# Will this change to a Trainium2 kernel pass its check?

The kernel runs 3 model parts in a row (sdxl, openelm, qwen317) on the 8 cores of one Trainium2 chip. It is written with Tile and Bass and kept as a source tree under src/, which a build step joins into one file. The check builds it, runs it in the instruction-level simulator with the race detector on, and compares the outputs with a reference. The source before the change passes.

## The change

~~~diff
--- a/src/common/stream.py
+++ b/src/common/stream.py
@@ -4,8 +4,8 @@
         return [(out, src)]
     return [(out[:, m], src[:, m]) for m in range(src.shape[1])]
 RUNS = dict.fromkeys([
-    "s_wcq01", "s_wcq11", "s_wup0", "s_wup1", "s_wdown0", "o_wo0", "o_wo1", "o_wo2", "o_wgate0", "o_wgate1", "o_wup1",
-    "o_wdown0", "q_wgate1", "q_wgate2", "q_wgate3", "q_wgate4",
+    "s_wcq01", "s_wcq11", "s_wup0", "s_wup1", "o_wo1", "o_wo2", "o_wgate0", "o_wup0", "o_wup1", "q_wgate0", "q_wgate1",
+    "q_wgate2",
 ], 800)
 class Stream:
     def __init__(self, k, loads, depth=12):
--- a/src/openelm/plan.py
+++ b/src/openelm/plan.py
@@ -16,10 +16,10 @@
 WEIGHTS = [
     *[region(f"o_wq{n}", [2, 3, 768], BF16, "s_ln3", "o_qkv", "s_ffn1") for n in range(2)],
     region("o_wkv", [2, 4, 3, 192], BF16, "s_ln3", "o_qkv", "s_ffn1"),
-    *[region(f"o_wo{n}", [2, 1536], BF16, ("s_ln3", "s_red1")[n // 2], "o_wo", ("s_ffn1", "s_red1")[n > 0]) for n in range(3)],
-    *[region(f"o_wgate{c}", [2, 3, 448], BF16, "s_red1", "q_ffn") for c in range(2)],
+    *[region(f"o_wo{n}", [2, 1536], BF16, ("s_ln3", "s_red1")[n // 2], "o_wo", "s_red1") for n in range(3)],
+    *[region(f"o_wgate{c}", [2, 3, 448], BF16, "s_red1", "q_ffn", ("s_red1", "o_attn")[c]) for c in range(2)],
     *[region(f"o_wup{c}", [2, 3, 448], BF16, "o_kv", "q_ffn", "o_attn") for c in range(2)],
-    *[region(f"o_wdown{n}", [2, 1536], BF16, "o_in", "q_ffn", ("o_attn", "o_ffn0")[n]) for n in range(2)],
+    *[region(f"o_wdown{n}", [2, 1536], BF16, "o_in", "q_ffn", "o_ffn0") for n in range(2)],
 ]
 WORK = [
     *[region(f"o_rms{n}_small", [8], F32, s, s) for n, s in ((1, "o_in"), (2, "o_wo"))],
--- a/src/qwen317/plan.py
+++ b/src/qwen317/plan.py
@@ -2,7 +2,7 @@
 from src.qwen317.config import PARTS
 from src.sdxl.plan import region, use
 START = {"gate": ["o_attn"] + ["o_ffn0"] * 5, "up": ["o_ffn0"] * 3 + ["q_in"] * 3}
-LOAD = {("gate", j): "o_ffn0" if j < 3 else "q_in" if j < 5 else "q_ffn" for j in range(6)} | {("up", j): "q_ffn" for j in range(6)}
+LOAD = {("gate", j): "o_ffn0" if j < 2 else "q_in" if j < 3 else "q_ffn" for j in range(6)} | {("up", j): "q_ffn" for j in range(6)}
 REGIONS = [
     region("q_weigh", [2, 64], F32, "s_ln1", "q_in"),
     region("q_twice", [2], F32, "s_ln1", "s_ln1"),
--- a/src/schedule.py
+++ b/src/schedule.py
@@ -58,10 +58,10 @@
     at(k, "s_attn")
     selfattn.attend(k)
     k.arena.now = AT["s_ckv"]
+    x1 = oproj.begin(k)
     ckv.project(k)
     issued = k.nc.gpsimd.memset(k.tile("mark")[:], 0.0)
     k.exchange.settle(2)
-    x1 = oproj.begin(k)
     warm(k, 5)
     resume(k, "s_oproj", behind=issued)
     oproj.self_out(k, x1)
@@ -84,7 +84,7 @@
     o_load.mask(k)
     q_inputs.place(k)
     k.find_index("a")
-    warm(k, 4)
+    warm(k, 6)
     ffn.critical(k, "mm")
     resume(k, "s_red1")
     k.arena.set_banks(tr=(0, 1), mm=(2, 3, 6), bg=(4, 5), wide=(6, 3), acc=(7,), stat=(7,), warm=(7,))
--- a/src/sdxl/ckv.py
+++ b/src/sdxl/ckv.py
@@ -11,7 +11,7 @@
         k.copy("av"[quad % 2], memT[:, 4 * quad : 4 * quad + 4, :], ps[:])
 def project(k):
     nc, memT, w = k.nc, k.tile("s_memT"), k.tile("s_wckv")
-    ps = k.bank("mm", [P, 2, cfg.CK])
+    ps = k.bank("stat", [P, 2, cfg.CK])
     chain(nc, ps[:], ((memT[:, kt, :], w[:, :, kt, :]) for kt in range(cfg.SRC_KT)))
     own = k.tile("s_ckv")
     nc.vector.tensor_copy(own[:], ps[:])
~~~

## Review

The change moves load stages of weights, the order of oproj.begin and ckv.project, and a PSUM bank. What does src/schedule.py order around these stages, and which banks does each set_banks line give?

~~~text
$ cat -n src/schedule.py | sed -n '1,80p'
1	from src.common import consts, vectors
2	from src.common.arena import Arena
3	from src.common.core import Core
4	from src.common.exchange import Exchange
5	from src.common.order import Filler, warm
6	from src.common.pipeline import Sems
7	from src.common.stages import AT
8	from src.common.stream import Stream
9	from src.openelm import attn as o_attn
10	from src.openelm import ffn as o_ffn
11	from src.openelm import inputs as o_inputs
12	from src.openelm import load as o_load
13	from src.openelm import plan as o_plan
14	from src.openelm import qkv as o_qkv
15	from src.qwen317 import ffn as q_ffn
16	from src.qwen317 import inputs as q_inputs
17	from src.qwen317 import load as q_load
18	from src.qwen317 import plan as q_plan
19	from src.sdxl import ckv, crossattn, ffn, ln1, load, oproj, qkv, selfattn
20	from src.sdxl import config as cfg
21	from src.sdxl.plan import REGIONS, USES
22	LOADS = [
23	    "s_wk", "s_wv", "s_mem", "s_wq", "s_wo", "s_wckv",
24	    *[f"s_w{n}{j}{part}" for n in ("cq", "co") for part in range(2) for j in range(2)],
25	    *[f"s_w{n}{j}" for n in ("gate", "up", "down") for j in range(2)],
26	    "o_wq0", "o_wq1", "o_wkv", "o_wo0", "o_wo1", "o_wo2", *[f"o_w{n}{c}" for n in ("gate", "up", "down") for c in range(2)],
27	    *[f"q_wgate{j}" for j in range(6)], *[f"q_wup{j}" for j in range(6)], *[f"q_wdown{n}{m}" for n in range(2) for m in range(6)],
28	]
29	def at(k, stage):
30	    k.arena.now = AT[stage]
31	    k.stream.pump()
32	def resume(k, stage, early=False, behind=None):
33	    k.stream.gate([[*gate, *filter(None, [behind])] for gate in k.exchange.gates(early)])
34	    at(k, stage)
35	def sdxl(k):
36	    load.columns(k)
37	    load.x_tiles(k)
38	    consts.early(k, cfg.EPS)
39	    qkv.prepare(k)
40	    load.pad(k)
41	    k.exchange.open(sends=21, more=["s_xown"])
42	    consts.moves(k)
43	    k.stream.pump(until="s_wckv")
44	    k.stream.small("vectors", vectors.load(k) + o_load.head_gains(k))
45	    k.find_index("s")
46	    k.nc.gpsimd.tensor_copy(k.tile("s_cols32")[:], k.tile("s_cols")[:])
47	    k.arena.set_banks(tr=(0, 1, 6, 7), warm=(5,))
48	    at(k, "s_ln1")
49	    warm(k, 20)
50	    ln1.run(k)
51	    consts.sums(k)
52	    k.find_index("p")
53	    k.later = load.own_half_rows(k) + o_load.rope_inputs(k) + o_load.mask_inputs(k) + o_load.gains(k)
54	    at(k, "s_qkv")
55	    k.arena.set_banks(tr=(0, 1), mm=(2, 3, 4, 5), acc=(6, 7), stat=(7,), row=(2, 3, 4, 5), wide_row=(2, 4), warm=(6,))
56	    qkv.run(k)
57	    k.stream.gate([[k.nc.gpsimd.memset(k.tile("mark")[:], 0.0)]])
58	    at(k, "s_attn")
59	    selfattn.attend(k)
60	    k.arena.now = AT["s_ckv"]
61	    ckv.project(k)
62	    issued = k.nc.gpsimd.memset(k.tile("mark")[:], 0.0)
63	    k.exchange.settle(2)
64	    x1 = oproj.begin(k)
65	    warm(k, 5)
66	    resume(k, "s_oproj", behind=issued)
67	    oproj.self_out(k, x1)
68	    k.exchange.settle()
69	    at(k, "s_cq")
70	    crossattn.queries(k)
71	    at(k, "s_cattn")
72	    crossattn.attend(k)
73	    at(k, "s_co")
74	    oproj.cross_out(k)
75	    at(k, "s_ln3")
76	    ffn.norm_and_gather(k)
77	    resume(k, "s_ffn1")
78	    k.arena.set_banks(tr=(0, 1), mm=(4, 5, 2, 3), wide=(6,), stat=(7,), warm=(7,))
79	    ffn.keep(k, 0, ffn.begin(k, 0, "mm", more=False))
80	    y1 = ffn.begin(k, 1, "wide")
~~~

Lines 47 to 78 of src/schedule.py showed mm=(2,3,4,5), acc=(6,7), stat=(7,) and warm=(6,) for the s_ckv stage; acc and stat overlap in bank 7. What follows in the file, and where do o_ and q_ stages resume?

~~~text
$ cat -n src/schedule.py | sed -n '80,150p'
80	    y1 = ffn.begin(k, 1, "wide")
81	    for which in ("vectors", "vectors3"):
82	        vectors.turn(k, which)
83	    o_load.rope(k)
84	    o_load.mask(k)
85	    q_inputs.place(k)
86	    k.find_index("a")
87	    warm(k, 4)
88	    ffn.critical(k, "mm")
89	    resume(k, "s_red1")
90	    k.arena.set_banks(tr=(0, 1), mm=(2, 3, 6), bg=(4, 5), wide=(6, 3), acc=(7,), stat=(7,), warm=(7,))
91	    k.filler.add(ffn.background(k, 0, "bg"))
92	    k.filler.take(4)
93	    warm(k, 1)
94	    ffn.reduce(k, 1, y1)
95	    ffn.send_out(k, 1)
96	def openelm(k):
97	    k.arena.now = AT["o_in"]
98	    o_load.pad(k)
99	    k.stream.pump()
100	    ffn.store(k, 1)
101	    k.nc.gpsimd.memset(k.tile("o_V")[:, :, :, 64:65], 1.0)
102	    o_inputs.run(k)
103	    at(k, "o_qkv")
104	    o_qkv.run(k)
105	    at(k, "o_kv")
106	    o_qkv.share_kv(k)
107	    resume(k, "o_attn", early=True)
108	    o_attn.attend(k)
109	    at(k, "o_wo")
110	    o_attn.project(k)
111	    k.filler.drain()
112	    k.nc.gpsimd.memset(k.tile("s_y_all0")[:, 0, 0:1], 0.0)
113	    k.nc.gpsimd.tensor_copy(k.tile("mark")[0:1], k.tile("o_h2T_all0")[0:1, 0, 0:1])
114	    for half in range(2):
115	        ffn.send_part(k, 0, half)
116	    issued = k.nc.gpsimd.memset(k.tile("mark")[:], 0.0)
117	    resume(k, "o_ffn0", behind=issued)
118	    k.exchange.settle(2)
119	    o_ffn.critical(k, 0, "mm")
120	    k.stream.gate(k.exchange.gates())
121	    k.exchange.settle(3)
122	    ffn.reduce(k, 0)
123	    ffn.send_out(k, 0)
124	    k.filler.add(o_ffn.background(k, 1, "bg"))
125	    k.filler.take(5)
126	    y1 = o_ffn.begin(k, 0, "wide")
127	    at(k, "o_red0")
128	    o_ffn.total(k, 0, y1)
129	    at(k, "q_in")
130	    q_inputs.run(k, y1)
131	    issued = k.nc.gpsimd.memset(k.tile("mark")[:], 0.0)
132	    k.stream.gate([[issued], [issued]])
133	    k.exchange.gates()
134	    k.exchange.settle()
135	    k.filler.drain()
136	    o_ffn.send_parts(k, 1)
137	def qwen(k):
138	    at(k, "q_ffn")
139	    k.arena.set_banks(tr=(0, 1), mm=(2, 3, 6, 7), bg=(4, 5), wide=(0, 1), warm=(4,))
140	    ffn.store(k, 0)
141	    q_ffn.run(k, lambda: k.exchange.to_first("o_y_all0", k.tile("o_y0")[0:64]))
142	    y2 = q_ffn.begin(k)
143	    y1 = o_ffn.begin(k, 1, "bg")
144	    o_ffn.total(k, 1, y1)
145	    k.nc.vector.tensor_copy(k.tile("o_y1")[0:64], y1)
146	    k.exchange.to_first("o_y_all1", k.tile("o_y1")[0:64])
147	    o_ffn.store(k, 0, "s")
148	    o_ffn.store(k, 1, "a", behind=[*k.exchange.waits, *k.stream.sections])
149	    at(k, "q_out")
150	    for n in range(2):
~~~

Lines 107 to 134 of src/schedule.py showed gates at o_attn and o_ffn0 and in q_in. How does src/common/stream.py turn LOADS, RUNS and the gates into queues and semaphores?

~~~text
$ cat -n src/common/stream.py | sed -n '1,80p'
1	from src.common.order import after
2	def by_block(out, src):
3	    if len(src.shape) < 3 or src.ap[1][0] == src.shape[-1]:
4	        return [(out, src)]
5	    return [(out[:, m], src[:, m]) for m in range(src.shape[1])]
6	RUNS = dict.fromkeys([
7	    "s_wcq01", "s_wcq11", "s_wup0", "s_wup1", "s_wdown0", "o_wo0", "o_wo1", "o_wo2", "o_wgate0", "o_wgate1", "o_wup1",
8	    "o_wdown0", "q_wgate1", "q_wgate2", "q_wgate3", "q_wgate4",
9	], 800)
10	class Stream:
11	    def __init__(self, k, loads, depth=12):
12	        self.k, self.todo, self.count, self.gates = k, list(loads), 0, []
13	        self.sections = []
14	        self.sems = [k.tc.alloc_semaphore(f"stream{n}") for n in range(depth)]
15	    def gate(self, gates):
16	        self.gates = gates
17	    def start(self):
18	        name, parts = self.todo.pop(0)
19	        tile = self.k.tile(name)
20	        self.section(name, [tile], [piece for part, src in parts for piece in by_block(part(tile), src)], RUNS.get(name))
21	    def small(self, name, loads):
22	        self.section(name, [*{tile.tensor.name: tile for tile, _, _ in loads}.values()], [load[1:] for load in loads])
23	    def section(self, name, tiles, copies, run=None):
24	        k, kw, sem = self.k, {'max_dma_last_dim': run} if run else {}, self.sems[self.count % len(self.sems)]
25	        self.count += 1
26	        with k.tc.tile_critical(name=f"load_{name}", done={(sem, 16 * len(copies)): tiles}) as section:
27	            for out, src in copies:
28	                k.nc.sync.dma_start(out=out, in_=src, **kw).then_inc(sem, 16)
29	        self.sections = [*self.sections[1 - len(self.sems) :], section]
30	        for inst in self.gates[0] if self.gates else ():
31	            after(k.tc, section, inst.ins, "the stream pauses for an exchange")
32	        self.gates = self.gates[-1:]
33	    def pump(self, until=None):
34	        k = self.k
35	        while self.todo and k.arena.regions[self.todo[0][0]].load <= k.arena.now:
36	            name = self.todo[0][0]
37	            self.start()
38	            if name == until:
39	                break
~~~

Lines 33 to 39 of src/common/stream.py showed that pump stops at the first name whose load stage lies ahead, and line 24 cycles twelve semaphores. How does src/common/arena.py place regions, use load, and hand out PSUM banks?

~~~text
$ cat -n src/common/arena.py | sed -n '1,80p'
1	from concourse import mybir
2	from src.common.stages import ORDER
3	SBUF_BYTES = 191 * 1024
4	BANKS = 8
5	BANK_BYTES = 2048
6	SIZES = {mybir.dt.float32: 4, mybir.dt.bfloat16: 2}
7	class Region:
8	    def __init__(self, name, shape, dtype, first, last, load=None):
9	        self.name, self.shape, self.dtype, self.first, self.last, self.offset = name, shape, dtype, first, last, None
10	        self.load = first if load is None else load
11	        size = SIZES[dtype]
12	        for n in shape[1:]:
13	            size *= n
14	        self.bytes = -(-size // 32) * 32
15	    def meets(self, other):
16	        return self.first <= other.last and other.first <= self.last
17	class Use:
18	    def __init__(self, name, buffer, shape, first, last, at=0):
19	        self.name, self.buffer, self.shape, self.first, self.last, self.at, self.size = name, buffer, shape, first, last, at, 1
20	        for n in shape:
21	            self.size *= n
22	    def view(self, tile):
23	        dims = "abcd"[: len(self.shape)]
24	        sizes = dict(zip(dims, self.shape))
25	        return tile[:, self.at : self.at + self.size].rearrange(f"p ({' '.join(dims)}) -> p {' '.join(dims)}", **sizes)
26	    def meets(self, other):
27	        apart = self.at >= other.at + other.size or other.at >= self.at + self.size
28	        return self.buffer == other.buffer and not apart and self.first <= other.last and other.first <= self.last
29	WEIGHTS = [(1, 1), (1, 0.5), (0.5, 0.5), (2, 1), (1, 2), (0, 1), (1, 0), (0.25, 0.5), (0.5, 1)]
30	def pack(regions, capacity=SBUF_BYTES):
31	    for n, (a, b) in enumerate(WEIGHTS):
32	        try:
33	            return place(sorted(regions, key=lambda r: -(r.bytes**a) * (r.last - r.first + 1) ** b), capacity)
34	        except MemoryError as e:
35	            if n == len(WEIGHTS) - 1:
36	                raise e
37	def place(regions, capacity):
38	    placed = []
39	    for r in regions:
40	        busy = sorted((o.offset, o.offset + o.bytes) for o in placed if o.meets(r))
41	        at = 0
42	        for lo, hi in busy:
43	            if at + r.bytes <= lo:
44	                break
45	            at = max(at, hi)
46	        if at + r.bytes > capacity:
47	            raise MemoryError(f"no room for {r.name} ({r.bytes} bytes, stages {r.first} to {r.last}) at {at}")
48	        r.offset = at
49	        placed.append(r)
50	    return {r.name: r for r in regions}
51	class Arena:
52	    def __init__(self, sbuf, psum, regions, uses):
53	        self.sbuf, self.psum, self.regions, self.now, self.serial = sbuf, psum, pack(regions), 0, 0
54	        self.banks, self.turn, self.uses = {}, {}, {u.name: u for u in uses}
55	        for u in uses:
56	            for other in uses:
57	                assert u is other or not u.meets(other), f"{u.name} and {other.name} meet in {u.buffer}"
58	    def check(self, name):
59	        r = self.uses[name] if name in self.uses else self.regions[name]
60	        assert r.first <= self.now <= r.last, f"{name} is planned for {ORDER[r.first]} to {ORDER[r.last]}, not {ORDER[self.now]}"
61	    def tile(self, name):
62	        r = self.regions[name]
63	        return self.sbuf.tile(list(r.shape), r.dtype, name=name, offset=r.offset)
64	    def set_banks(self, **groups):
65	        self.banks, self.turn = groups, dict.fromkeys(groups, 0)
66	    def bank(self, group, shape, dtype=mybir.dt.float32):
67	        choice = self.banks[group]
68	        first = choice[self.turn[group] % len(choice)]
69	        self.turn[group] += 1
70	        self.serial += 1
71	        return self.psum.tile(list(shape), dtype, name=f"{group}_{self.serial}", offset=first * BANK_BYTES)
~~~

Lines 15 and 40 of src/common/arena.py keep regions apart by first and last stage, and the load field is read in line 35 of src/common/stream.py. Which regions, stages and load points does src/openelm/plan.py give?

~~~text
$ cat -n src/openelm/plan.py | sed -n '1,70p'
1	from src.common.core import BF16, F32
2	from src.sdxl.plan import region, use
3	SMALL = [
4	    region("o_cs_in", [64], BF16, "start", "s_ffn1"),
5	    region("o_cs32", [64], F32, "s_ffn1", "s_ffn1"),
6	    region("o_g_in", [2, 64], BF16, "start", "s_ffn1"),
7	    region("o_gains", [2, 64], F32, "s_ffn1", "s_ffn1"),
8	    region("o_rope", [2, 4, 64], F32, "s_ffn1", "o_kv"),
9	    region("o_qtok", [1], F32, "start", "s_ffn1"),
10	    region("o_ktok", [256], F32, "s_ffn1", "s_ffn1"),
11	    region("o_mask", [256], BF16, "s_ffn1", "o_attn"),
12	    region("o_row_g_a", [384], BF16, "start", "o_in"),
13	    region("o_row_g_m", [384], BF16, "start", "o_wo"),
14	    region("o_pick", [2, 64], F32, "start", "q_ffn"),
15	]
16	WEIGHTS = [
17	    *[region(f"o_wq{n}", [2, 3, 768], BF16, "s_ln3", "o_qkv", "s_ffn1") for n in range(2)],
18	    region("o_wkv", [2, 4, 3, 192], BF16, "s_ln3", "o_qkv", "s_ffn1"),
19	    *[region(f"o_wo{n}", [2, 1536], BF16, ("s_ln3", "s_red1")[n // 2], "o_wo", ("s_ffn1", "s_red1")[n > 0]) for n in range(3)],
20	    *[region(f"o_wgate{c}", [2, 3, 448], BF16, "s_red1", "q_ffn") for c in range(2)],
21	    *[region(f"o_wup{c}", [2, 3, 448], BF16, "o_kv", "q_ffn", "o_attn") for c in range(2)],
22	    *[region(f"o_wdown{n}", [2, 1536], BF16, "o_in", "q_ffn", ("o_attn", "o_ffn0")[n]) for n in range(2)],
23	]
24	WORK = [
25	    *[region(f"o_rms{n}_small", [8], F32, s, s) for n, s in ((1, "o_in"), (2, "o_wo"))],
26	    *[region(f"o_rms{n}_sq", [384], BF16, s, s) for n, s in ((1, "o_in"), (2, "o_wo"))],
27	    region("o_h1", [384], BF16, "o_in", "o_in"),
28	    region("o_h1T", [3, 128], BF16, "o_in", "o_qkv"),
29	    region("o_sq", [4, 64], F32, "o_qkv", "o_kv"),
30	    region("o_qk_small", [16], F32, "o_qkv", "o_kv"),
31	    *[region(f"o_{n}", [4, 64], F32, "o_qkv", "o_kv") for n in ("xr", "t1", "t2")],
32	    region("o_qkv", [5, 64], BF16, "o_qkv", "o_kv"),
33	    region("o_QT", [12, 32], BF16, "o_kv", "o_attn"),
34	    region("o_kvT", [128], BF16, "o_kv", "o_wo"),
35	    region("o_V", [2, 3, 65], BF16, "o_in", "o_attn"),
36	    region("o_vT", [3, 256], BF16, "o_attn", "o_attn"),
37	    *[region(f"o_p{n}", [256], BF16, "o_attn", "o_attn") for n in range(3)],
38	    region("o_small", [8], F32, "o_kv", "o_attn"),
39	    region("o_pT", [6, 128], BF16, "o_attn", "o_attn"),
40	    region("o_mix", [3, 64], BF16, "o_attn", "o_wo"),
41	    region("o_mixT", [6, 32], BF16, "o_wo", "o_wo"),
42	    region("o_h2", [384], BF16, "o_wo", "o_wo"),
43	    *[region(f"o_h2T{half}", [12, 16], BF16, "o_wo", "o_red0") for half in range(2)],
44	    region("o_x1", [384], F32, "o_wo", "q_ffn"),
45	    *[region(f"o_act{n}", [128], BF16, "o_ffn0", "q_ffn") for n in range(4)],
46	    region("o_hid0", [4, 128], BF16, "o_ffn0", "o_ffn0"),
47	    region("o_hid1", [4, 128], BF16, "o_ffn0", "q_ffn"),
48	    region("o_part0", [4, 384], BF16, "o_ffn0", "o_red0"),
49	    region("o_part1", [4, 384], BF16, "o_ffn0", "q_out"),
50	    region("o_y0", [384], BF16, "o_red0", "q_out"),
51	    region("o_y1", [384], BF16, "q_ffn", "end"),
52	]
53	REGIONS = SMALL + WEIGHTS + WORK
54	USES = [
55	    use("o_kvT_all", "x_d", [8, 96], "s_red1", "o_attn"),
56	    *[use(f"o_h2T_all{half}", "x_e", [8, 192], "s_red1", ("o_ffn0", "q_in")[half], 1536 * half) for half in range(2)],
57	    use("o_part_all0", "x_a", [8, 384], "o_in", "o_red0"),
58	    use("o_part_all1", "x_d", [8, 384], "o_wo", "q_ffn"),
59	    use("o_y_all0", "x_g", [8, 384], "q_in", "end"),
60	    use("o_y_all1", "x_e", [8, 384], "q_ffn", "end"),
61	]
~~~

The o_ regions in src/openelm/plan.py keep their first and last stages under the change, so the edits of this file move no offset. What do gates, settle and the sends of src/common/exchange.py count and wait for?

~~~text
$ cat -n src/common/exchange.py | sed -n '1,80p'
1	from concourse import mybir
2	from concourse.replica_groups import get_cc_xor_peer_info
3	from src.common.core import CORES
4	GROUPS = [list(range(CORES))]
5	PIECES = {"s_kv_peer": 2, "s_op_all": 2, "s_part_all1": 2, "s_part_all0": 2, "q_part_all": 2, "q_y_all": 2}
6	class Exchange:
7	    def __init__(self, k):
8	        self.k, self.block, self.cc, self.sems, self.flying, self.sent, self.arrivals = k, None, None, {}, [], {}, []
9	        self.waits = []
10	    def open(self, sends, more=()):
11	        uses = self.k.arena.uses.values()
12	        names = [f"{u.name}:{n}" if n else u.name for u in uses for n in range(PIECES.get(u.name, 1))] + [*more]
13	        tiles = [self.k.tile(n) for n in dict.fromkeys([*(u.buffer for u in uses), *more])]
14	        self.block = self.k.tc.collective(replica_groups=GROUPS, shared_outs=[t[:] for t in tiles], sems=len(names) + sends)
15	        self.cc = self.block.__enter__()
16	        self.sems, self.local = dict(zip(names, self.cc.sems)), list(self.cc.sems[len(names) :])
17	    def settle(self, count=None):
18	        now, self.flying = (self.flying, []) if count is None else (self.flying[:count], self.flying[count:])
19	        for local, inc, srcs in now:
20	            for src in srcs:
21	                name = next(n for n, t in self.k.tiles.items() if t.tensor.name == src.tensor.name)
22	                assert self.k.arena.regions[name].last >= self.k.arena.now, f"{name} is gone, its packets may not be"
23	            self.sent[local] = self.cc.wait_inc(local, inc, acquire_for_writing=srcs, block_collective=True)
24	            self.waits.append(self.sent[local].ins)
25	    def gates(self, early=False):
26	        waits, self.arrivals = self.arrivals, []
27	        sent = [self.sent.get(local, arrival) for local, arrival in waits]
28	        return sent, sent if early else [arrival for _, arrival in waits]
29	    def close(self):
30	        self.settle()
31	        assert not self.local, f"{len(self.local)} sends less than planned"
32	        self.block.__exit__(None, None, None)
33	    def _broadcast(self, name, src, dst, critical, **form):
34	        dst, local = self.k.tile(name)[:] if dst is None else dst, self.local.pop()
35	        inc = self.cc.remote_dma_broadcast_einops(dst, src, remote_sem=self.sems[name], local_sem=local, **form)
36	        self._announce(name, inc, local, self.k.nc.gpsimd.remote_dma_broadcast_local_sem_inc, [src], dst, critical)
37	    def _announce(self, name, inc, local, local_inc, srcs, dst, critical=True):
38	        self.flying.append((local, local_inc, srcs))
39	        arrival = self.cc.wait_inc(self.sems[name], inc, acquire=[dst])
40	        self.waits.append(arrival.ins)
41	        if critical:
42	            self.arrivals.append((local, arrival))
43	    def gather(self, name, src, pattern, dst=None, critical=True):
44	        self._broadcast(name, src, dst, critical, repeat=pattern)
45	    def scatter(self, name, src, pattern, dst=None, critical=True):
46	        self._broadcast(name, src, dst, critical, rearrange=pattern)
47	    def swap(self, pieces):
48	        local = [self.local.pop() for _ in pieces]
49	        for arm in self.k.tc.SwitchCoreId([mybir.EngineType.Pool], n=128):
50	            peer = get_cc_xor_peer_info(arm.logical, 1)
51	            engines = bin(peer.peer_dma_mask).count("1")
52	            for (name, _, _, ends), sem in zip(pieces, local):
53	                dst, src = ends(arm.logical % CORES)
54	                self.cc.remote_dma(dst, src, remote_sem=self.sems[name], local_sem=sem, pid=peer.peer_pid, routing_id=peer.peer_routing_id, dma_engine_mask=peer.peer_dma_mask)
55	        for (name, dst, srcs, _), sem in zip(pieces, local):
56	            self._announce(name, engines, sem, engines, srcs, dst, False)
57	    def to_first(self, name, src=None, rows=None):
58	        dst, sem = self.k.tile(name.split(":")[0])[rows or slice(0, src.shape[0])], self.sems[name]
59	        src, own = dst[:, 0, :] if src is None else src, src is None
60	        for arm in self.k.tc.SwitchCoreId([mybir.EngineType.Pool], n=128):
61	            rank = arm.logical % CORES
62	            if rank:
63	                peer = get_cc_xor_peer_info(arm.logical, rank)
64	                self.cc.remote_dma(dst[:, rank, :], src, remote_sem=sem, pid=peer.peer_pid, routing_id=peer.peer_routing_id, dma_engine_mask=peer.peer_dma_mask)
65	            else:
66	                peers = [get_cc_xor_peer_info(arm.logical + r, r) for r in range(1, CORES)]
67	                if not own:
68	                    self.k.nc.gpsimd.tensor_copy(dst[:, 0, :], src)
69	                self.cc.wait_inc(sem, sum(bin(p.peer_dma_mask).count("1") for p in peers), acquire=[dst])
~~~

Lines 17 to 24 of src/common/exchange.py showed that settle(2) takes the two oldest flying sends and line 22 asserts their tiles are still planned. Now oproj.begin comes before it. What does oproj.begin read, write and borrow from the banks?

~~~text
$ cat -n src/sdxl/oproj.py | sed -n '1,38p'
1	from src.common.core import P
2	from src.common.linear import chain
3	from src.common.norms import layer_norm_pair
4	from src.common.order import warm
5	from src.common.rows import affine, halves, project, strides, turned
6	from src.common.vectors import column, turn
7	from src.sdxl import config as cfg
8	def row_banks(k):
9	    return [k.bank("row", [P, 320])[:] for _ in range(2)]
10	def begin(k):
11	    outs, x = row_banks(k), k.tile("s_xown")
12	    own = lambda n, j: x[0:64, j * cfg.SPLIT : (j + 1) * cfg.SPLIT]
13	    project(k, outs, [0], lambda n: k.tile("regroup")[0:64, :], own, cfg.SPLIT, bias="sdxl_b_o", more="first")
14	    return outs
15	def self_out(k, outs):
16	    nc, got, place, x1 = k.nc, k.tile("s_op_all"), k.tile("s_own_rows"), k.tile("s_x1")
17	    for c, out in enumerate(outs):
18	        chain(nc, out, ((place[:, r % 2, c, :], got[:, r, :]) for r in range(8)), first=False)
19	    h2, h2T = k.tile("s_h2"), k.tile("s_h2T")
20	    layer_norm_pair(k, halves(h2), outs, cfg.EPS, "s_ln2", lambda: (turn(k, "vectors5"), warm(k, 1)), lambda: warm(k, 6), True)
21	    for out, ps in zip(halves(x1), outs):
22	        nc.scalar.copy(out, ps)
23	    view, tmp = (lambda t: t[:].rearrange("p m (j i) -> p m j i", j=2)), k.tile("s_ln2_t")
24	    wide = lambda column: column.rearrange("p (m j) -> p m j", j=2).unsqueeze(3).to_broadcast([P, 5, 2, 64])
25	    gain, bias = (wide(column(k, f"sdxl_{n}_c", "vectors5")) for n in "gb")
26	    for lo, hi in ((0, 2), (2, 5)):
27	        ps, part = turned(k, strides(h2, 5)[lo:hi]), slice(lo, hi)
28	        affine(k, view(h2T)[:, part], view(ps), gain[:, part], bias[:, part], view(tmp)[:, part])
29	def square(k, name, j, m):
30	    part = int(m > 1)
31	    return k.tile(f"s_w{name}{j}{part}")[:, m - 2 * part, :]
32	def cross_out(k):
33	    mT, outs = k.tile("s_mixcT"), row_banks(k)
34	    weight = lambda n, j: square(k, "co", *n)[:, j * cfg.SPLIT : (j + 1) * cfg.SPLIT]
35	    project(k, outs, ORDER, lambda n: mT[:, n[1], 64 * n[0] : 64 * n[0] + 64], weight, cfg.SPLIT, bias="sdxl_b_co")
36	    for out, ps, x in zip(halves(k.tile("s_x2")), outs, halves(k.tile("s_x1"))):
37	        k.nc.vector.tensor_add(out, ps, x)
38	ORDER = [(j, m) for m in range(5) for j in range(2)]
~~~

The hazards named so far are bank 7 shared by stat and acc, the move of oproj.begin, and the load stages against their semaphores and gates. What does src/sdxl/ckv.py take and send besides the bank, and how does it read it?

~~~text
$ cat -n src/sdxl/ckv.py | sed -n '1,31p'
1	from src.common.core import BF16, P
2	from src.common.linear import chain
3	from src.sdxl import config as cfg
4	def prepare(k):
5	    mem, memT = k.tile("s_mem"), k.tile("s_memT")
6	    for quad in range(4):
7	        ps = k.bank("tr", [P, 4, P], BF16)
8	        for n in range(4):
9	            kt = 4 * quad + n
10	            k.nc.tensor.transpose(ps[:, n, :], mem[:, kt : kt + 16 * (P - 1) + 1 : 16], k.ident[:])
11	        k.copy("av"[quad % 2], memT[:, 4 * quad : 4 * quad + 4, :], ps[:])
12	def project(k):
13	    nc, memT, w = k.nc, k.tile("s_memT"), k.tile("s_wckv")
14	    ps = k.bank("mm", [P, 2, cfg.CK])
15	    chain(nc, ps[:], ((memT[:, kt, :], w[:, :, kt, :]) for kt in range(cfg.SRC_KT)))
16	    own = k.tile("s_ckv")
17	    nc.vector.tensor_copy(own[:], ps[:])
18	    k.exchange.gather("s_ckv_all", own[:].rearrange("p t c -> p (t c)"), "R p c -> S p R c", dst=k.tile("s_ckv_all")[:].rearrange("p r t c -> p r (t c)"), critical=False)
19	def values(k):
20	    nc, V, flat = k.nc, k.tile("s_Vc"), k.tile("s_cv")
21	    nc.vector.tensor_copy(flat[:].rearrange("p (r c) -> p r c", r=8), k.tile("s_ckv_all")[:, :, 1, :])
22	    nc.vector.tensor_copy(V[:, :, 0:64], flat[:].rearrange("p (h e) -> p h e", e=64))
23	def flatten(k):
24	    k.nc.gpsimd.memset(k.tile("s_Vc")[:, :, 64:65], 1.0)
25	    k.nc.scalar.copy(k.tile("s_ck")[:].rearrange("p (r c) -> p r c", r=8), k.tile("s_ckv_all")[:, :, 0, :])
26	    values(k)
27	def turn(k, half):
28	    ps, lo = k.bank("tr", [P, 5, P], BF16), 5 * half
29	    for t in range(5):
30	        k.nc.tensor.transpose(ps[:, t, :], k.tile("s_ck")[:, (lo + t) * P : (lo + t + 1) * P], k.ident[:])
31	    k.nc.scalar.copy(k.tile("s_kcT")[:, lo : lo + 5, :], ps[:])
~~~

Before ckv.project and oproj.begin stands selfattn.attend at line 59 of src/schedule.py. Which banks of the acc, stat, mm and row groups does src/sdxl/selfattn.py leave live, and which sends does it start?

~~~text
$ cat -n src/sdxl/selfattn.py | sed -n '1,78p'
1	from src.common import pipeline
2	from src.common.core import ACT, ALU, BF16, P, X
3	from src.common.order import warm
4	from src.sdxl.qkv import keys, values
5	PAIRS = [((0, 0), (0, 1)), ((0, 2), (0, 3)), ((0, 4), (1, 4)), ((1, 0), (1, 1)), ((1, 2), (1, 3))]
6	LAST = {2: 0, 4: 1}
7	def scores(k, n):
8	    nc, banks = k.nc, [k.bank("mm", [P, 512]) for _ in range(2)]
9	    if n > 1:
10	        warm(k, 1, ps=banks[0])
11	    for half, kv in enumerate(("s_kv", "s_kv_peer")):
12	        for s, (par, h) in zip(banks, PAIRS[n]):
13	            m, rows = h // 2, slice(h % 2 * 64, h % 2 * 64 + 64)
14	            q = k.tile("s_QT")[rows, m, par:256:2]
15	            nc.tensor.matmul(s[:, half * 256 : half * 256 + 256], q, keys(k.tile(kv))[rows, m, :], start=True, stop=True)
16	    for i, s in enumerate(banks):
17	        u = 2 * n + i
18	        nmax = k.tile("s_nmax")[:, u : u + 1]
19	        nc.vector.tensor_reduce(out=nmax, in_=s[:], axis=X, op=ALU.max, negate=True)
20	        nc.scalar.activation(k.tile(f"s_P{u % 4}")[:], s[:], ACT.Exp, bias=nmax, scale=1.0)
21	def turn(k, u):
22	    p, pT, ps = k.tile(f"s_P{u % 4}"), k.tile(f"s_PT{u % 4}"), k.bank("tr", [P, 4, P], BF16)
23	    for kt in range(4):
24	        k.nc.tensor.transpose(ps[:, kt, :], p[:, kt * P : (kt + 1) * P], k.ident[:])
25	    k.copy("va"[u % 2], pT[:], ps[:])
26	def mix(k, u, outs):
27	    par, h = PAIRS[u // 2][u % 2]
28	    pT = k.tile(f"s_PT{u % 4}")
29	    for kt in range(4):
30	        V = values(k.tile("s_kv" if kt < 2 else "s_kv_peer"))
31	        k.nc.tensor.matmul(outs[par][:, h, :], pT[:, kt, :], V[:, kt % 2, h, :], start=kt == 0, stop=kt == 3)
32	def finish(k, par, outs):
33	    r = k.tile("s_rec")[:, par * 5 : par * 5 + 5]
34	    out = k.tile("s_mix")[:, par, :].rearrange("p (h e) -> p h e", e=64)
35	    k.nc.vector.reciprocal(r, outs[par][:, :, 64])
36	    k.nc.vector.tensor_mul(out, outs[par][:, :, 0:64], r.unsqueeze(2).to_broadcast([P, 5, 64]))
37	def lines(k, par):
38	    mix, ps = k.tile("s_mix"), k.bank("tr", [P, 3, P], BF16)
39	    for kt, at in enumerate((0, 128, 192)):
40	        k.nc.tensor.transpose(ps[:, kt, :], mix[:, par, at : at + P], k.ident[:])
41	    k.nc.vector.tensor_copy(k.tile(f"s_mixT{par}")[:], ps[:])
42	def products(k, par, cs):
43	    mT, op, w = k.tile(f"s_mixT{par}"), k.tile(f"s_op{par}"), k.tile("s_wo")
44	    rhs = lambda c, kt: w[:, kt, cs[c] * 320 : (cs[c] + 1) * 320]
45	    pipeline.products(k, "mm", [mT, w], op, [op[:, c, :] for c in cs], lambda kt: mT[:, kt, :], rhs, 3, 320)
46	def send(k, par):
47	    name = ("s_op_all", "s_op_all:1")[par]
48	    dst = k.tile("s_op_all")[64 * par : 64 * par + 64, :, :]
49	    k.exchange.scatter(name, k.tile(f"s_op{par}")[:], "R (S q) j c -> S (j q) R c", dst=dst)
50	def attend(k):
51	    for load in k.later:
52	        load()
53	    outs = [k.bank("acc", [P, 5, 65]) for _ in range(2)]
54	    scores(k, 0)
55	    scores(k, 1)
56	    warm(k, 6)
57	    for n in range(len(PAIRS)):
58	        turn(k, 2 * n)
59	        turn(k, 2 * n + 1)
60	        if n + 2 < len(PAIRS):
61	            scores(k, n + 2)
62	        if n:
63	            mix(k, 2 * n - 2, outs)
64	            mix(k, 2 * n - 1, outs)
65	        if n - 1 in LAST:
66	            finish(k, LAST[n - 1], outs)
67	    lines(k, 0)
68	    mix(k, 8, outs)
69	    mix(k, 9, outs)
70	    finish(k, 1, outs)
71	    k.exchange.settle()
72	    products(k, 0, (0, 1))
73	    lines(k, 1)
74	    products(k, 0, (2, 3))
75	    send(k, 0)
76	    products(k, 1, (0, 1))
77	    products(k, 1, (2, 3))
78	    send(k, 1)
~~~

Lines 11 to 14 of src/sdxl/oproj.py showed that begin holds two row banks until self_out, and in src/sdxl/selfattn.py line 53 takes the acc banks, which finish at lines 66 and 70 reads ahead of the sends. The stages named in regions and loads are compared by number. Which order does the list of stages have, on which pump and first and last depend?

~~~text
$ cat -n src/common/stages.py | sed -n '1,5p'
1	ORDER = [
2	    "start", "s_ln1", "s_qkv", "s_attn", "s_ckv", "s_oproj", "s_cq", "s_cattn", "s_co", "s_ln3", "s_ffn1",
3	    "s_red1", "o_in", "o_qkv", "o_kv", "o_attn", "o_wo", "o_ffn0", "o_red0", "q_in", "q_ffn", "q_out", "end",
4	]
5	AT = {name: n for n, name in enumerate(ORDER)}
~~~

The load table of src/qwen317/plan.py moves gate tiles j of 2 to 4 to later stages. Which first stages and regions does the file give for the gate, up and down weights, and which load do the down weights have?

~~~text
$ cat -n src/qwen317/plan.py | sed -n '1,25p'
1	from src.common.core import BF16, F32
2	from src.qwen317.config import PARTS
3	from src.sdxl.plan import region, use
4	START = {"gate": ["o_attn"] + ["o_ffn0"] * 5, "up": ["o_ffn0"] * 3 + ["q_in"] * 3}
5	LOAD = {("gate", j): "o_ffn0" if j < 3 else "q_in" if j < 5 else "q_ffn" for j in range(6)} | {("up", j): "q_ffn" for j in range(6)}
6	REGIONS = [
7	    region("q_weigh", [2, 64], F32, "s_ln1", "q_in"),
8	    region("q_twice", [2], F32, "s_ln1", "s_ln1"),
9	    *[region(f"q_w{n}{j}", [3 if j < 5 else 1, 768], BF16, START[n][j], "q_ffn", LOAD.get((n, j))) for n in ("gate", "up") for j in range(6)],
10	    *[region(f"q_wdown{n}{m}", [hi - lo], BF16, ("q_in", "q_ffn")[n], "q_ffn", "q_ffn") for n, (lo, hi, _) in enumerate(PARTS) for m in range(6)],
11	    region("q_rms_small", [8], F32, "q_in", "q_in"),
12	    region("q_rms_sq", [384], BF16, "q_in", "q_in"),
13	    region("q_h", [384], BF16, "q_in", "q_in"),
14	    region("q_hT", [16, 16], BF16, "q_in", "q_ffn"),
15	    region("q_place", [4, 128], BF16, "s_ffn1", "q_ffn"),
16	    *[region(f"q_act{n}", [128], BF16, "q_ffn", "q_ffn") for n in range(6)],
17	    region("q_hid", [6, 128], BF16, "q_ffn", "q_ffn"),
18	    region("q_loaded", [1], BF16, "q_ffn", "q_ffn"),
19	    *[region(f"q_part{n}", [(hi - lo) // cols, cols], BF16, "q_ffn", "end") for n, (lo, hi, cols) in enumerate(PARTS)],
20	]
21	USES = [
22	    use("q_hT_all", "x_c", [8, 256], "o_ffn0", "q_ffn"),
23	    use("q_part_all", "x_a", [8, 256], "q_in", "q_out"),
24	    use("q_y_all", "x_c", [8, 256], "q_out", "end"),
25	]
~~~

The stage q_ffn now takes more gate loads before q_ffn.run at line 141 of src/schedule.py. The o_ weights o_wgate1 and o_wdown0 are loaded later under the change too. Which function of src/openelm/ffn.py reads which weight, and at which stage?

~~~text
$ cat -n src/openelm/ffn.py | sed -n '1,34p'
1	from src.common import mlp, pipeline
2	from src.common.core import ACT, P
3	from src.common.linear import chain
4	from src.openelm import config as cfg
5	def parts(k, half):
6	    hT, hid, part = k.tile(f"o_h2T_all{half}"), k.tile(f"o_hid{half}"), k.tile(f"o_part{half}")
7	    rhs = lambda n: hT[:, :, 16 * n : 16 * n + 16]
8	    weight = lambda i, n, cols: k.tile(f"o_w{('gate', 'up')[i]}{n % 4 // 2}")[:, n % 2, n // 4, cols]
9	    down = lambda c, mt: k.tile(f"o_wdown{mt // 2}")[:, mt % 2, cfg.PIECE * c : cfg.PIECE * (c + 1)]
10	    acts = [k.tile(f"o_act{n}") for n in range(4)]
11	    first = (hid, P, cfg.KT, rhs, weight, cfg.MTS, ACT.Silu, acts)
12	    return first, ([part[:, j, :] for j in range(4)], lambda mt: hid[:, mt, :], down, 4, cfg.PIECE)
13	def critical(k, half, banks):
14	    first, second = parts(k, half)
15	    reads = [k.whole(n) for n in (f"o_h2T_all{half}", f"o_hid{half}", *(f"o_w{n}{j}" for n in ("gate", "up", "down") for j in range(2)))]
16	    pipeline.mlp(k, banks, reads, first[0], first[7], [first], [(k.tile(f"o_part{half}"), 0, second)])
17	    send_parts(k, half)
18	def background(k, half, banks):
19	    first, second = parts(k, half)
20	    yield from mlp.hidden(k, banks, *first)
21	    yield from mlp.down(k, banks, *second)
22	def send_parts(k, half):
23	    part = k.tile(f"o_part{half}")
24	    k.exchange.scatter(f"o_part_all{half}", part[:], "R (S q) j c -> S (q j) R c", dst=k.tile(f"o_part_all{half}")[0:64, :, :], critical=half == 0)
25	def begin(k, half, group):
26	    ps = k.bank(group, [P, cfg.PIECE])[0:64]
27	    k.nc.tensor.matmul(ps, k.tile("o_pick")[:, half, :], k.tile("o_x1")[:], start=True, stop=False)
28	    return ps
29	def total(k, half, ps):
30	    got = k.tile(f"o_part_all{half}")
31	    chain(k.nc, ps, ((k.ident[0:64, 0:64], got[0:64, r, :]) for r in range(8)), first=False)
32	def store(k, half, engine="s", behind=()):
33	    rows = k.outs[1].rearrange("(h s q) (j c) -> h (q j) s c", h=2, s=8, j=4)
34	    k.store(rows[half], k.tile(f"o_y_all{half}")[0:64], engine, behind)
~~~

Lines 7 to 16 of src/openelm/ffn.py read the gate, up and down weights at critical, after the o_ffn0 pump at line 117 of src/schedule.py, which issues the late load of o_wdown0; o_wgate1 is due at the o_attn pump of line 107. Does the check agree that no hazard fires?

## Verdict

1. The change moves oproj.begin ahead of ckv.project, puts the latter in the stat bank, delays loads, and edits RUNS and the warm count.
2. PSUM: row turns (2,3,4,5) lie within mm, so begin's open sums could meet an mm bank in ckv.project. The new tile is in stat bank 7 (schedule.py 55), apart from rows and warm bank 6. Bank 7 was acc's second bank, likely released by finish (selfattn.py 70); the copy at ckv.py 17 reads the new tile before self_out's layer norm.
3. Exchange: begin sends nothing, so settle(2) still takes the two s_op sends.
4. SBUF: first and last stages stay, and arena.py places by these; each edited load is later, not before first. Stages along LOADS stay in order. o_wgate1 and o_wdown0 are pumped by o_ffn0, ahead of o_ffn.critical; q gate tiles by q_ffn, ahead of q_ffn.run.
5. Semaphores: section order and hence each ring index stay.
6. Gates: gated sections wait for instructions already traced, so no cycle shows.
7. Open: max_dma_last_dim (stream.py 24); new names o_wup0 and q_wgate0 match the shapes of o_wup1 and q_wgate1, which had it. The heaviest risk, step 2, comes out ordered.

Forecast: passes.

## The check

~~~text
tile_stack_sdxl_openelm_qwen317.py: 37 modules, 1738 lines
Relative error of output 0 in the simulator: 5.028e-03
Relative error of output 1 in the simulator: 6.243e-03
Relative error of output 2 in the simulator: 7.350e-03
1 passed
~~~

## What the pass rests on

The check passed with relative errors near 5e-3 to 7e-3, so the changed kernel has no fault that the run shows. The open question is which mm bank ckv.project would take after begin: how many mm banks does src/sdxl/qkv.py take ahead of it?

~~~text
$ cat -n src/sdxl/qkv.py | sed -n '1,42p'
1	from src.common.core import ACT, P
2	from src.common.linear import chain
3	from src.sdxl import ckv
4	from src.sdxl import config as cfg
5	from src.sdxl.load import own_rows
6	def keys(kv):
7	    return kv[:, 0:768].rearrange("p (m n) -> p m n", m=3)
8	def values(kv):
9	    return kv[:, 768:1418].rearrange("p (t h e) -> p t h e", t=2, h=5)
10	def prepare(k):
11	    kv = k.tile("s_kv")
12	    k.nc.gpsimd.memset(keys(kv)[64:128, 2, :], 0.0)
13	    k.nc.gpsimd.memset(values(kv)[:, :, :, 64:65], 1.0)
14	def swap(k, n, *more):
15	    cols = (slice(0, 768), slice(768, 1418))[n]
16	    dst, src = k.tile("s_kv_peer")[:, cols], k.tile("s_kv")[:, cols]
17	    k.exchange.swap([(("s_kv_peer", "s_kv_peer:1")[n], dst, [src], lambda rank: (dst, src)), *more])
18	def run(k):
19	    nc, hT, QT, kv = k.nc, k.tile("s_hT"), k.tile("s_QT"), k.tile("s_kv")
20	    wq, wk, wv, K, V = k.tile("s_wq"), k.tile("s_wk"), k.tile("s_wv"), keys(kv), values(kv)
21	    def tokens_moving(w, cols, rows):
22	        ps = k.bank("mm", [P, 256])
23	        chain(nc, ps[:rows, :], ((w[:, kt, cols], hT[:, kt, :]) for kt in range(cfg.KT)))
24	        return ps
25	    for m in range(3):
26	        rows = 128 if m < 2 else 64
27	        ps = tokens_moving(wk, slice(m * P, m * P + rows), rows)
28	        k.copy("va"[m % 2], K[:rows, m, :], ps[:rows, :])
29	    swap(k, 0)
30	    for t in range(2):
31	        ps = k.bank("mm", [P, cfg.GROUP_COLS])
32	        chain(nc, ps[:], ((hT[:, kt, t * P : (t + 1) * P], wv[:, kt, :]) for kt in range(cfg.KT)))
33	        k.copy("av"[t], V[:, t, :, 0:64], ps[:].rearrange("p (h e) -> p h e", e=64))
34	    swap(k, 1, own_rows(k))
35	    ckv.prepare(k)
36	    for m in range(3):
37	        rows = 128 if m < 2 else 64
38	        ps = tokens_moving(wq, slice(m * P, m * P + rows), rows)
39	        if m % 2:
40	            nc.vector.tensor_scalar_mul(QT[:rows, m, :], ps[:rows, :], cfg.SCALE)
41	        else:
42	            nc.scalar.activation(QT[:rows, m, :], ps[:rows, :], ACT.Copy, scale=cfg.SCALE)
~~~

The loops of src/sdxl/qkv.py stand at lines 25, 30 and 36. Which values have GROUP, KT, CK and the other names in src/sdxl/config.py?

~~~text
$ grep -rnE = src/sdxl/config.py
1:TOKENS, WIDTH, DIM = 512, 1280, 64
2:SRC_WIDTH = 2048
3:HIDDEN = 5120
4:GROUP_HEADS = 5
5:GROUP_COLS = GROUP_HEADS * DIM
6:HALF = TOKENS // 2
7:KT = WIDTH // 128
8:SRC_KT = SRC_WIDTH // 128
9:HID = HIDDEN // 8
10:HT = HID // 128
11:SPLIT = WIDTH // 2
12:CK = WIDTH // 8
13:QUARTER = WIDTH // 4
14:EPS = 1e-5
15:SCALE = 0.125
16:ALL = ("core_a", "core_b", "hbm")
17:GROUP = ("core_a", "core_b")
18:SPEC = {
~~~

The loops at lines 25, 30 and 36 of src/sdxl/qkv.py take 8 mm banks; ten scores and four pairs of products bring 26, so mm would give bank 4, not the row banks 2 and 3. What do the docs say of a pool tile placed by offset over one still to be read?

~~~text
$ grep -rnE 'offset=|waiting for tile slot|released|release of' docs/trainium-docs/programming-models/02-tile.md
(library or docs, not printed)
~~~

The grep pointed to the part on tile offsets in 02-tile.md.

~~~text
$ cat -n docs/trainium-docs/programming-models/02-tile.md | sed -n '46,66p'
(library or docs, not printed)
~~~

Does the scheduler keep the traced order on an engine, so that ckv.project cannot slip behind self_out?

~~~text
$ grep -rnE 'traced order|program order|reorder|in order of|priority' docs/trainium-docs/programming-models/02-tile.md
(library or docs, not printed)
~~~

Line 110 of 02-tile.md states that Tile preserves dependencies rather than the order of tracing; what this means for ckv.project and self_out stays open here. Does a load of o_wdown one stage after its reader fail, as the changed load stages must avoid?

The change delays o_wdown0 to o_ffn0, the last stage pumped before o_ffn.critical reads both down weights (schedule.py 117 to 119, openelm/ffn.py 13 to 16). The check in src/common/arena.py compares stages, not contents. With the stage o_red0 the stream issues the loads at line 127, after critical. The matmuls should then read o_wdown0 unwritten, or bytes of an earlier tensor there. The stat bank matters less: counted by turns, mm would give bank 4, free of begin's rows 2 and 3.

~~~diff
--- a/src/openelm/plan.py
+++ b/src/openelm/plan.py
@@ -19,7 +19,7 @@
     *[region(f"o_wo{n}", [2, 1536], BF16, ("s_ln3", "s_red1")[n // 2], "o_wo", "s_red1") for n in range(3)],
     *[region(f"o_wgate{c}", [2, 3, 448], BF16, "s_red1", "q_ffn", ("s_red1", "o_attn")[c]) for c in range(2)],
     *[region(f"o_wup{c}", [2, 3, 448], BF16, "o_kv", "q_ffn", "o_attn") for c in range(2)],
-    *[region(f"o_wdown{n}", [2, 1536], BF16, "o_in", "q_ffn", "o_ffn0") for n in range(2)],
+    *[region(f"o_wdown{n}", [2, 1536], BF16, "o_in", "q_ffn", "o_red0") for n in range(2)],
 ]
 WORK = [
     *[region(f"o_rms{n}_small", [8], F32, s, s) for n, s in ((1, "o_in"), (2, "o_wo"))],
~~~

Bad read: the check should report that a matmul in the mlp section of o_ffn.critical reads o_wdown0 uninitialized or last written through another tensor; less likely, the build refuses the read of an unwritten tile.

~~~text
tile_stack_sdxl_openelm_qwen317.py: 37 modules, 1738 lines
E   concourse.bass_interp.WorkerFailure: Worker process crashed during simulation: 1 (exit code 1), 2 (exit code 1), 3 (exit code 1), 4 (exit code 1), 5 (exit code 1), 6 (exit code 1), 7 (exit code 1), 8 (exit code 1)
E   Worker 1 raised RuntimeError: Attempt to read data for sbuf tensor o_wdown0_2729 (id: 177) accessed memory that's potentially conflicting with
E     - s_hid1_1688 (debug: Some(OpDebugInfo(OpDebugInfoData { op_name: None, tensorizer_id: None, filename: Some("tile_stack_sdxl_openelm_qwen317.py"), lineno: Some(122), bass_funcname: Some("common_arena__Arena.tile"), kernel_name: Some("test_tile_stack_sdxl_openelm_qwen317:timed_kernel"), 
E    [len(self.mem_ids) = 220]
E   caused by RuntimeError: in instruction I-2858: OpDebugInfo(OpDebugInfoData { op_name: None, tensorizer_id: None, filename: Some("tile_stack_sdxl_openelm_qwen317.py"), lineno: Some(344), bass_funcname: Some("common_pipeline__down"), kernel_name: Some("test_tile_stack_sdxl_openelm_qwen317:timed_kernel"), 
E   (The other workers' errors are in this exception's `raised`, and on stderr.)
1 failed
~~~

## Why

In the changed src/openelm/plan.py both o_wdown tiles have the load stage o_ffn0. In src/schedule.py, resume at line 117 pumps that stage, so their loads are traced ahead of o_ffn.critical at line 119, which reads both tiles; this version passed. With the load stage set to o_red0, pumped at line 127, the check failed: worker 1 reported, in common_pipeline__down, that a read of o_wdown0 met memory potentially conflicting with s_hid1. This bears out the place of these loads alone; the runs do not isolate the earlier oproj.begin, the stat bank, the RUNS edits, the warm count or the other load stages. In these runs, the kernel held where the o_wdown loads were traced ahead of the o_ffn.critical that reads them, and failed where they were traced after it.

Read before the verdict: src/schedule.py:1-80, src/schedule.py:80-150, src/common/stream.py:1-80, src/common/arena.py:1-80, src/openelm/plan.py:1-70, src/common/exchange.py:1-80, src/sdxl/oproj.py:1-38, src/sdxl/ckv.py:1-31, src/sdxl/selfattn.py:1-78, src/common/stages.py:1-5, src/qwen317/plan.py:1-25, src/openelm/ffn.py:1-34.
